# Will this change to a Trainium2 kernel pass its check?

The kernel runs 3 model parts in a row (beit, dsv2, gptneo) on the 8 cores of one Trainium2 chip. It is written with Tile and Bass and kept as a source tree under src/, which a build step joins into one file. The check builds it, runs it in the instruction-level simulator with the race detector on, and compares the outputs with a reference. The source before the change passes.

## The change

~~~diff
--- a/src/beit/attention.py
+++ b/src/beit/attention.py
@@ -4,7 +4,7 @@
 from src.common.gemm import chain
 from src.common.rows import evacuate
 from src.common.section import Section
-from src.common.types import ALU, BF
+from src.common.types import ALU, BF, CORES
 def load_bias(k, b):
     table = k.ins["beit_pos_bias"]
     for h in range(HEADS):
@@ -48,30 +48,42 @@
         h, i = units[u]
         dst = pT[h][:, :, i * 128:(i + 1) * 128]
         done["e", u] = s.on(engine, [turns[u % 2], pT[h]], lambda: evacuate(getattr(nc, engine), dst, turns[u % 2][:], nc), tickets(("T", u)))
-    def product(h):
-        last = [("e", h * TILES + i) for i in range(TILES)]
-        done["O", h] = s.pe([outs[h], b.v, pT[h]], lambda: chain(nc, outs[h][:], [(b.v[:, r, h, :], pT[h][:, r, :]) for r in range(TILES)]), tickets(*last))
-    def divide(h):
+    def product(u):
+        h, i = units[u]
+        cols = slice(i * 128, (i + 1) * 128)
+        done["O", u] = s.pe([outs[h], b.v, pT[h]], lambda: chain(nc, outs[h][:, cols], [(b.v[:, r, h, :], pT[h][:, r, cols]) for r in range(TILES)]), tickets(("e", u)))
+    def divide(h, first, last):
         mine, sums = slice(h * HEAD, (h + 1) * HEAD), slice((1 - h) * HEAD, (2 - h) * HEAD)
-        inverse = softmax.invert(k, s, total[mine, :], total, outs[h][sums, :], outs[h], tickets(("O", h)))
-        for cols, n, at in ((slice(0, FRONT), OWN_FRONT, 0), (slice(FRONT, None), OWN - OWN_FRONT, OWN_FRONT)):
-            view = lambda t, cols=cols, n=n: t[mine, cols].rearrange("p (s i) -> p s i", i=n)
-            s.dve([outs[h], total, b.mix], lambda v=view, a=at, c=n: nc.vector.tensor_tensor(b.mix[mine, :, a:a + c], v(outs[h]), v(total), ALU.mult), [inverse])
-    for step in ((score, 0), (score, 1), (score, 2), (bias, 0), (exp, 0), (bias, 1), (exp, 1), (score, 3), (bias, 2)):
-        step[0](step[1])
+        cols = slice(first * 128, last * 128)
+        inverse = softmax.invert(k, s, total[mine, cols], total, outs[h][sums, cols], outs[h], tickets(("O", h * TILES + last - 1)))
+        if first == 0:
+            move(h, mine, slice(0, FRONT), OWN_FRONT, slice(0, OWN_FRONT), slice(0, CORES), inverse)
+        for lo, hi in pieces(first, last):
+            n = OWN - OWN_FRONT
+            move(h, mine, slice(FRONT + lo * n, FRONT + hi * n), n, slice(OWN_FRONT, OWN), slice(lo, hi), inverse)
+    def move(h, mine, cols, n, at, cores, inverse):
+        view = lambda t: t[mine, cols].rearrange("p (s i) -> p s i", i=n)
+        s.dve([outs[h], total, b.mix], lambda: nc.vector.tensor_tensor(b.mix[mine, cores, at], view(outs[h]), view(total), ALU.mult), [inverse])
+    for u in range(3):
+        score(u)
+        bias(u)
+        exp(u)
+    score(3)
     for u in range(len(units)):
         turn(u)
         if u + 4 < len(units):
             score(u + 4)
-        if u + 2 < len(units):
-            exp(u + 2)
         if u + 3 < len(units):
             bias(u + 3)
-        out(u, "vector" if u % 2 else "scalar")
-        if u == TILES:
-            product(0)
-            divide(0)
-    product(1)
-    divide(1)
+            exp(u + 3)
+        if u > 0:
+            product(u - 1)
+        out(u, "scalar" if u in (3, 6) else "vector")
+    product(len(units) - 1)
+    divide(0, 0, TILES)
+    divide(1, 0, TILES)
     s.run()
+def pieces(first, last):
+    n = OWN - OWN_FRONT
+    return [(-(-(max(first * 128, FRONT) - FRONT) // n), (last * 128 - FRONT) // n)]
 
--- a/src/beit/prologue.py
+++ b/src/beit/prologue.py
@@ -1,5 +1,7 @@
 import concourse.bass as bass
+from src.beit import weights
 from src.beit.config import EPS, FRONT, J, OWN, OWN_FRONT, TILES
+from src.common.gemm import idle
 from src.common.norms import row_stats, rsqrt
 from src.common.rows import evacuate
 from src.common.types import ALU, BF, F32
@@ -10,28 +12,41 @@
     x, eng, rest = k.ins["beit_x"], k.nc.gpsimd, OWN - OWN_FRONT
     eng.dma_start(b.xo[0:OWN_FRONT, :], x[bass.ds(me * OWN_FRONT, OWN_FRONT), :])
     eng.dma_start(b.xo[OWN_FRONT:OWN, :], x[bass.ds(me * rest + FRONT, rest), :])
-def norm(k, b):
+def run(k, b):
+    bank = k.arena.ps("stat", [128, 512])
+    idle(k, bank, b.x[0][:, 0:512], 12)
+    weights.bias(k, b)
+    mv = k.arena.small("mv", [128, TILES, 2], F32)
+    rstd = k.arena.small("rstd1", [128, TILES], F32)
+    def stats(i):
+        row_stats(k, b.x[i], mv[:, i, :], k.arena.small("stats", [128, 2, 6], F32, bufs=2))
+    def scale(i):
+        rsqrt(k, rstd[:, i:i + 2], mv[:, i:i + 2, 1], EPS)
+    def apply(i):
+        k.nc.vector.tensor_scalar(b.hn[i][:], b.x[i][:], mv[:, i, 0:1], rstd[:, i:i + 1], ALU.subtract, ALU.mult)
+    stats(0)
+    stats(1)
+    scale(0)
+    stats(2)
+    apply(0)
+    apply(1)
+    stats(3)
+    scale(2)
+    weights.add_bias(k, b)
+    apply(2)
+    apply(3)
+    weights.gains(k, b)
+    for i in range(TILES):
+        turn(k, b, i)
+        if i == 1:
+            idle(k, bank, b.hn[0][:, 0:512], 4)
+def turn(k, b, i):
     nc = k.nc
-    for pair in range(TILES // 2):
-        mv = k.arena.small("mv", [128, 2, 2], F32, bufs=2)
-        rstd = k.arena.small("rstd1", [128, 2], F32, bufs=2)
-        for i in range(2):
-            stats = k.arena.small("stats", [128, 2, 6], F32, bufs=2)
-            row_stats(k, b.x[2 * pair + i], mv[:, i, :], stats)
-        rsqrt(k, rstd[:], mv[:, :, 1], EPS)
-        for i in range(2):
-            n = 2 * pair + i
-            normed = nc.vector.tensor_scalar(b.hn[n][:], b.x[n][:], mv[:, i, 0:1], rstd[:, i:i + 1], ALU.subtract, ALU.mult)
-    k.order.mark("beit rows", normed)
-def turn(k, b):
-    nc, ident = k.nc, k.consts.ident
-    for i in range(TILES):
-        ps = k.arena.ps("tr", [128, J, 128], BF)
-        cols = b.hn[i][:].rearrange("t (p j) -> t j p", j=J)
-        for j in range(J):
-            nc.tensor.transpose(ps[:, j, :], cols[:, j, :], ident[:])
-        out = b.hT[:, :, i * 128:(i + 1) * 128]
-        evacuate(nc.scalar if i % 2 else nc.vector, out, ps[:], nc)
+    ps = k.arena.ps("tr", [128, J, 128], BF)
+    cols = b.hn[i][:].rearrange("t (p j) -> t j p", j=J)
+    for j in range(J):
+        nc.tensor.transpose(ps[:, j, :], cols[:, j, :], k.consts.ident[:])
+    evacuate(nc.scalar if i % 2 else nc.vector, b.hT[:, :, i * 128:(i + 1) * 128], ps[:], nc)
 def turn_own(k, b):
     nc, ident = k.nc, k.consts.ident
     ps = k.arena.ps("tr", [128, J, OWN], BF)
--- a/src/beit/weights.py
+++ b/src/beit/weights.py
@@ -24,16 +24,17 @@
         (b.wup, [(b.wup[:], i["beit_w_up"][:, :].rearrange("(p j) n -> p j n", j=J))]),
         (b.wdown, [(b.wdown[:], i["beit_w_down"][:, :].rearrange("(p m) n -> p m n", m=M))]),
     ])
-def fold(k, b):
+def bias(k, b):
+    bias = vec(b, "b_a")
+    b.bias_ps, b.row_ps = k.arena.ps("mix", [128, 2]), k.arena.ps("gemm", [1, 128])
+    for w in range(2):
+        chain(k.nc, b.bias_ps[:, w:w + 1], [(b.wqkv[:, w, j, :], bias[:, j:j + 1]) for j in range(J)])
+    chain(k.nc, b.row_ps[:], [(bias[:, j:j + 1], b.wqkv[:, 2, j, :]) for j in range(J)])
+def add_bias(k, b):
+    k.nc.vector.tensor_tensor(b.beff[:, 0:2], b.bias_ps[:], b.cols[:, 0:2], ALU.add)
+    k.nc.vector.tensor_tensor(b.v_row[:], b.row_ps[:], b.bv_row[:], ALU.add)
+def gains(k, b):
     nc = k.nc
-    ps = k.arena.ps("stat", [128, 2])
-    row = k.arena.ps("mix", [1, 128])
-    bias = vec(b, "b_a")
-    for w in range(2):
-        chain(nc, ps[:, w:w + 1], [(b.wqkv[:, w, j, :], bias[:, j:j + 1]) for j in range(J)])
-    chain(nc, row[:], [(bias[:, j:j + 1], b.wqkv[:, 2, j, :]) for j in range(J)])
-    nc.vector.tensor_tensor(b.beff[:, 0:2], ps[:], b.cols[:, 0:2], ALU.add)
-    nc.vector.tensor_tensor(b.v_row[:], row[:], b.bv_row[:], ALU.add)
     nc.scalar.copy(b.gain[:], vec(b, "g_a"))
     slices = b.wqkv[:].rearrange("p w j n -> p j w n")
     fold_gain(k, nc.scalar, slices[:, 0:J // 2], b.gain[:, 0:J // 2], J // 2)
--- a/src/common/gemm.py
+++ b/src/common/gemm.py
@@ -4,12 +4,12 @@
         inst = nc.tensor.matmul(out, lhsT, rhs, start=first and i == 0, stop=last and i == end)
     return inst
 def warm(k, section, bank, rhs, tile, count):
-    def emit():
-        for _ in range(count):
-            inst = k.nc.tensor.matmul(bank[:, 0:rhs.shape[1]], k.consts.ident[:], rhs, start=True, stop=True)
-        return inst
     if count:
-        section.pe([bank, tile, k.consts.ident], emit)
+        section.pe([bank, tile, k.consts.ident], lambda: idle(k, bank, rhs, count))
+def idle(k, bank, rhs, count):
+    for _ in range(count):
+        inst = k.nc.tensor.matmul(bank[:, 0:rhs.shape[1]], k.consts.ident[:], rhs, start=True, stop=True)
+    return inst
 def fold_ranks(nc, out, ident, slots):
     chain(nc, out, [(ident, s) for s in slots])
 
--- a/src/dsv2/close.py
+++ b/src/dsv2/close.py
@@ -1,7 +1,7 @@
-from src.dsv2.config import J, OWN, T
+from src.dsv2.config import J, OWN
 from src.common.gemm import fold_ranks
 from src.common.rows import to_rows
-from src.common.types import ALU, BF, CORES
+from src.common.types import ALU, CORES
 def reduce(k, d, h):
     nc = k.nc
     js = slice(h * J, (h + 1) * J)
@@ -10,9 +10,9 @@
     nc.vector.tensor_tensor(d.y1T[h][:], ps[:], d.x3[:, js, :], ALU.add)
 def rows(k, d, h):
     to_rows(k, d.y1n[h], d.y1T[h], "tr", [k.nc.vector, k.nc.scalar])
-def landing(k, h):
-    return k.nc.dram_tensor(f"y1_rows{h}", [T, J * 128], BF)
-def store(k, d, h, box, rows):
-    box.gather(d.y1n[h][:], "R t d -> S (R t) d")
-    k.nc.sync.dma_start(k.outs[1][:, h * J * 128:(h + 1) * J * 128], rows[:, :])
+def send(d, h, box):
+    box.gather(d.y1n[h][:], "R t d -> S t R d")
+def store(k, d, h):
+    cols = slice(h * J * 128, (h + 1) * J * 128)
+    k.nc.sync.dma_start(k.outs[1][:, cols].rearrange("(r t) d -> t r d", t=OWN), d.rowsR[h][:])
 
--- a/src/dsv2/plan.py
+++ b/src/dsv2/plan.py
@@ -95,4 +95,5 @@
         sb = self.sb
         self.y1T = [sb("act", 27 * KB + 768 * h, [P, J, OWN], BF, f"y1T{h}") for h in range(HALVES)]
         self.y1n = [sb("act", 2 * KB * h, [OWN, J * P], BF, f"y1n{h}") for h in range(HALVES)]
+        self.rowsR = [sb("w_moe", 16 * KB * (h + 1), [OWN, CORES, J * P], BF, f"rowsR{h}") for h in range(HALVES)]
 
--- a/src/schedule.py
+++ b/src/schedule.py
@@ -35,7 +35,7 @@
         begin(k, b, d, g)
         beit(k, b, d)
         dsv2(k, d, b, g)
-        gptneo(k, g, d)
+        tail(k, d, g)
 def begin(k, b, d, g):
     b.weights()
     b.entry()
@@ -60,25 +60,23 @@
     dsv2_weights.second(k, d)
 def beit(k, b, d):
     with k.exchange.open(b.mixR[:]) as (mix,):
-        beit_prologue.turn_own(k, b)
-        beit_merge.prepare(k, b)
-        beit_prologue.norm(k, b)
-        beit_prologue.turn(k, b)
-        beit_weights.fold(k, b)
+        beit_prologue.run(k, b)
         beit_qkv.run(k, b)
         dsv2_fold.natural(k, d)
         beit_attention.run(k, b)
         beit_merge.send(b, mix)
     b.middle()
     with k.exchange.open(*(t[:] for t in b.h2R)) as h2:
+        beit_prologue.turn_own(k, b)
+        beit_merge.prepare(k, b)
         beit_weights.fold_up(k, b)
-        dsv2_fold.tables(k, d)
         beit_merge.run(k, b)
         beit_ffn.norm(k, b, h2)
     beit_close.prepare(k, b)
     b.ffn()
     with k.exchange.open(*(t[:] for t in b.partR)) as part:
         dsv2_weights.gate(k, d, after="beit h1")
+        dsv2_fold.tables(k, d)
         dsv2_fold.weights(k, d)
         beit_ffn.up(k, b)
         beit_ffn.down(k, b, part)
@@ -107,9 +105,6 @@
         dsv2_merge.reduce(k, d)
         dsv2_moe_norm.run(k, d, h3)
     behind_moe(k, d, b, g)
-    with k.exchange.open(*(t[:] for t in (*d.lastR, *d.part7R))) as boxes:
-        dsv2_moe_up.run(k, d)
-        dsv2_moe_down.run(k, d, boxes[:2], boxes[2:])
 def behind_moe(k, d, b, g):
     d.down_weights()
     g.weights()
@@ -123,26 +118,29 @@
     with k.exchange.open(d.xlR[:], rows[:, :, :]) as (xl, y0):
         dsv2_moe_norm.share_last(k, d, xl)
         beit_close.store(k, b, y0, rows)
-def gptneo(k, g, d):
-    gptneo_keys.turn(k, g)
+def tail(k, d, g):
     d.close()
     g.entry()
     g.heads()
     g.close()
-    rows = [dsv2_close.landing(k, h) for h in range(2)]
-    with k.exchange.open(*(r[:, :] for r in rows), g.partR[:]) as (y1a, y1b, y2):
+    with k.exchange.open(*(t[:] for t in (*d.lastR, *d.part7R, *d.rowsR, g.partR))) as (l0, l1, p0, p1, y1a, y1b, y2):
+        dsv2_moe_up.run(k, d)
+        dsv2_moe_down.run(k, d, (l0, l1), (p0, p1))
+        gptneo_keys.turn(k, g)
         dsv2_close.reduce(k, d, 0)
         dsv2_close.rows(k, d, 0)
-        dsv2_close.store(k, d, 0, y1a, rows[0])
+        dsv2_close.send(d, 0, y1a)
         gptneo_enter.run(k, g, d.lastR, d.xlR[:, 7])
+        dsv2_close.store(k, d, 0)
         gptneo_close.prepare(k, g)
         gptneo_qkv.run(k, g)
-        dsv2_close.reduce(k, d, 1)
         gptneo_attention.scores(k, g)
         gptneo_attention.soft(k, g)
+        dsv2_close.reduce(k, d, 1)
         gptneo_attention.mix(k, g)
         gptneo_close.project(k, g, y2)
         dsv2_close.rows(k, d, 1)
-        dsv2_close.store(k, d, 1, y1b, rows[1])
+        dsv2_close.send(d, 1, y1b)
         gptneo_close.store(k, g)
+        dsv2_close.store(k, d, 1)
 
~~~

## Review

The change moves the dsv2 MoE up and down phase into one exchange with the gptneo tail and adds rowsR tiles. How does src/schedule.py order the phases before the change?

~~~text
$ cat -n src/schedule.py | sed -n '1,80p'
1	from concourse import mybir
2	from src.beit import attention as beit_attention
3	from src.beit import close as beit_close
4	from src.beit import ffn as beit_ffn
5	from src.beit import merge as beit_merge
6	from src.beit import prologue as beit_prologue
7	from src.beit import qkv as beit_qkv
8	from src.beit import weights as beit_weights
9	from src.beit.plan import Plan as BeitPlan
10	from src.common.machine import Machine
11	from src.dsv2 import attention as dsv2_attention
12	from src.dsv2 import close as dsv2_close
13	from src.dsv2 import enter as dsv2_enter
14	from src.dsv2 import fold as dsv2_fold
15	from src.dsv2 import latent as dsv2_latent
16	from src.dsv2 import lift as dsv2_lift
17	from src.dsv2 import merge as dsv2_merge
18	from src.dsv2 import moe_down as dsv2_moe_down
19	from src.dsv2 import moe_norm as dsv2_moe_norm
20	from src.dsv2 import moe_up as dsv2_moe_up
21	from src.dsv2 import query as dsv2_query
22	from src.dsv2 import weights as dsv2_weights
23	from src.dsv2.plan import Plan as Dsv2Plan
24	from src.gptneo import attention as gptneo_attention
25	from src.gptneo import close as gptneo_close
26	from src.gptneo import enter as gptneo_enter
27	from src.gptneo import keys as gptneo_keys
28	from src.gptneo import qkv as gptneo_qkv
29	from src.gptneo import weights as gptneo_weights
30	from src.gptneo.plan import Plan as GptneoPlan
31	ORDERED = {mybir.EngineType.PE, mybir.EngineType.Activation, mybir.EngineType.DVE, mybir.EngineType.Pool}
32	def run(tc, ins, outs):
33	    with Machine(tc, ins, outs) as k, tc.manual_schedule(engines=ORDERED):
34	        b, d, g = BeitPlan(k), Dsv2Plan(k), GptneoPlan(k)
35	        begin(k, b, d, g)
36	        beit(k, b, d)
37	        dsv2(k, d, b, g)
38	        gptneo(k, g, d)
39	def begin(k, b, d, g):
40	    b.weights()
41	    b.entry()
42	    beit_prologue.load(k, b)
43	    beit_weights.vectors(k, b)
44	    beit_weights.first(k, b)
45	    b.heads()
46	    beit_attention.load_bias(k, b)
47	    k.consts.build()
48	    me = k.nc.gpsimd.partition_id()
49	    beit_prologue.load_own(k, b, me)
50	    beit_qkv.ones(k, b)
51	    beit_weights.second(k, b)
52	    d.tables()
53	    d.raw()
54	    d.attention_weights()
55	    d.moe_weights()
56	    g.vectors()
57	    dsv2_weights.vectors(k, d, me)
58	    gptneo_weights.vectors(k, g)
59	    dsv2_weights.first(k, d)
60	    dsv2_weights.second(k, d)
61	def beit(k, b, d):
62	    with k.exchange.open(b.mixR[:]) as (mix,):
63	        beit_prologue.turn_own(k, b)
64	        beit_merge.prepare(k, b)
65	        beit_prologue.norm(k, b)
66	        beit_prologue.turn(k, b)
67	        beit_weights.fold(k, b)
68	        beit_qkv.run(k, b)
69	        dsv2_fold.natural(k, d)
70	        beit_attention.run(k, b)
71	        beit_merge.send(b, mix)
72	    b.middle()
73	    with k.exchange.open(*(t[:] for t in b.h2R)) as h2:
74	        beit_weights.fold_up(k, b)
75	        dsv2_fold.tables(k, d)
76	        beit_merge.run(k, b)
77	        beit_ffn.norm(k, b, h2)
78	    beit_close.prepare(k, b)
79	    b.ffn()
80	    with k.exchange.open(*(t[:] for t in b.partR)) as part:
~~~

The printed lines show phases in order inside exchange.open blocks, with the engines PE, Activation, DVE and Pool held to manual order (line 31); the dsv2 tile placement is still unseen. Where does src/dsv2/plan.py place w_moe tiles, and which tiles share the region that rowsR would take?

~~~text
$ cat -n src/dsv2/plan.py | sed -n '1,80p'
1	from src.dsv2.config import EXPERT, HALVES, HEADS, HTILES, J, L, LAST, N, NOPE, OWN, QDIM, SHARED, T, TILES, VDIM
2	from src.common.types import BF, CORES, F32, P
3	KB = 1024
4	class Plan:
5	    def __init__(self, k):
6	        self.sb, self.small = k.arena.sb, k.arena.small
7	    def tables(self):
8	        sb = self.sb
9	        self.gains = self.small("gains", [P, 2, HALVES, J], BF)
10	        self.g_c = self.small("g_c", [P, L], BF)
11	        self.cos = self.small("cosT", [P, T], BF)
12	        self.sin = self.small("sinT", [P, T], BF)
13	        self.own_cos = sb("w_eff", 15 * KB, [P, OWN], BF, "own_cos")
14	        self.own_sin = sb("w_eff", 15 * KB + 128, [P, OWN], BF, "own_sin")
15	        self.staged = sb("w_moe", 0, [P, 2, TILES + 1, 32], BF, "staged")
16	    def natural(self):
17	        return self.sb("w_moe", KB, [P, 2, P], BF, "natural", bufs=4)
18	    def raw(self):
19	        sb = self.sb
20	        self.wq_raw = sb("w_raw", 0, [P, HALVES, J, HEADS * QDIM], BF, "wq_raw")
21	        self.wkv_raw = sb("w_raw", 12 * KB, [P, HALVES, J, L * P + 64], BF, "wkv_raw")
22	    def attention_weights(self):
23	        sb = self.sb
24	        self.wq = sb("w_eff", 0, [P, J, HEADS * QDIM], BF, "wq")
25	        self.wkv = sb("w_eff", 6 * KB, [P, J, L * P + 64], BF, "wkv")
26	        self.wlift = sb("w_att", 0, [P, L, HEADS * (NOPE + VDIM)], BF, "wlift")
27	        self.wo2 = sb("w_att", 4 * KB, [P, HEADS, N * P], BF, "wo2")
28	    def moe_weights(self):
29	        sb = self.sb
30	        self.wg = sb("w_moe", 0, [P, HALVES, J, EXPERT], BF, "wg")
31	        self.wu = sb("w_moe", 22 * KB, [P, HALVES, J, EXPERT], BF, "wu")
32	        self.wsg = sb("w_moe", 44 * KB, [P, HALVES, J, SHARED], BF, "wsg")
33	        self.wsu = sb("w_moe", 49 * KB + 512, [P, HALVES, J, SHARED], BF, "wsu")
34	    def down_weights(self):
35	        self.wd = self.sb("w_raw", 0, [P, HTILES, N * P], BF, "wd")
36	    def entry(self):
37	        sb = self.sb
38	        self.sq2 = sb("act", 24 * KB, [P, J, OWN], BF, "sq2")
39	        self.rstd2 = sb("act", 26 * KB, [P, OWN], F32, "rstd2")
40	        self.n = sb("act", 0, [P, J, OWN], BF, "n")
41	        self.nR = sb("act", KB, [P, CORES, J, OWN], BF, "nR")
42	    def latents(self):
43	        sb = self.sb
44	        self.lsq = sb("act", 26 * KB + 256, [P, L, OWN], BF, "lsq")
45	        self.lrstd = sb("act", 27 * KB + 256, [P, OWN], F32, "lrstd")
46	        self.lt = sb("act", 27 * KB + 512, [P, L, OWN], F32, "lt")
47	        self.kr = sb("act", 28 * KB + 512, [64, OWN], BF, "kr")
48	        self.krt = sb("act", 28 * KB + 640, [P, 2, OWN], F32, "krt")
49	        self.kv = sb("act", 7 * KB, [P, L + 1, OWN], BF, "kv")
50	        self.kvR = sb("act", 7 * KB + 512, [P, CORES, L + 1, OWN], BF, "kvR")
51	        self.kvC = sb("act", 12 * KB, [P, L + 1, T], BF, "kvC")
52	    def heads(self):
53	        sb = self.sb
54	        self.q = sb("act", 16 * KB, [P, HEADS, T], BF, "q")
55	        self.qr = sb("act", 17 * KB + 512, [P, T], BF, "qr")
56	        self.qrot = sb("act", 18 * KB + 256, [P, T], BF, "qrot")
57	        self.qt = sb("act", 28 * KB, [P, 2, T], F32, "qt")
58	        self.kn = sb("act", 20 * KB, [P, HEADS, T], BF, "kn")
59	        self.v2 = sb("act", 21 * KB + 512, [P, TILES, HEADS * VDIM], BF, "v2")
60	        self.total = sb("act", 33 * KB + 512, [P, T], F32, "total2")
61	        self.mix2 = sb("act", 32 * KB, [P, HEADS, T], BF, "mix2")
62	    def probs(self):
63	        return [self.sb("act", 24 * KB + 768 * i, [P, T], BF, f"p2{i}") for i in range(3)]
64	    def turned(self):
65	        return [self.sb("act", 27 * KB + 2304 * h, [P, TILES, T], BF, f"pT2{h}") for h in range(HEADS)]
66	    def merge(self):
67	        sb = self.sb
68	        self.part5 = [sb("act", 6 * KB * h, [P, CORES, J, OWN], BF, f"part5{h}") for h in range(HALVES)]
69	        self.part5R = [sb("act", (38 + 6 * h) * KB, [P, CORES, J * OWN], BF, f"part5R{h}") for h in range(HALVES)]
70	        self.x3 = sb("act", 24 * KB, [P, N, OWN], F32, "x3")
71	        self.sq3 = sb("act", 27 * KB, [P, N, OWN], BF, "sq3")
72	        self.xg = sb("act", 28 * KB + 512, [P, N, OWN], F32, "xg")
73	        self.h3 = [sb("act", 33 * KB + 512 + 768 * h, [P, J, OWN], BF, f"h3{h}") for h in range(HALVES)]
74	        self.h3R = [sb("act", (12 + 6 * h) * KB, [P, CORES, J, OWN], BF, f"h3R{h}") for h in range(HALVES)]
75	        self.rstd3 = sb("act", 10 * KB + 768, [P, OWN], F32, "rstd3")
76	    def moe(self):
77	        sb = self.sb
78	        self.hid2 = sb("act", 0, [P, HTILES, T], BF, "hid2")
79	        self.part7 = [sb("act", (38 + 6 * h) * KB, [P, CORES, J, OWN], BF, f"part7{h}") for h in range(HALVES)]
80	        self.part7R = [sb("act", (12 + 6 * h) * KB, [P, CORES, J * OWN], BF, f"part7R{h}") for h in range(HALVES)]
~~~

rowsR takes a fixed offset in w_moe, where dsv2/plan.py lines 30-31 also place wg and wu. Hazard opened: rowsR bytes in w_moe against wg, wu and gptneo tiles. Which pages in docs/ describe the shared outputs of a collective, their claim on entry and the overlap of tiles placed by offset?

~~~text
$ grep -rnE 'shared_outs|overlap|offset=' docs
(library or docs, not printed)
~~~

The docs search pointed to programming-models/02-tile.md lines 48-65 on placed tiles and 87 on writes by other cores. What does the page say of a claim through shared_outs and of a read of an older overlapped tile?

~~~text
$ cat -n docs/trainium-docs/programming-models/02-tile.md | sed -n '46,96p'
(library or docs, not printed)
~~~

The page says that the first write of a tile placed by offset waits for the last use of the tiles written earlier on those bytes; the lines read do not say when a collective claims its shared outputs. Which old tiles share the bytes of lastR, part7R and rowsR in lines 76 to 99 of the dsv2 plan?

~~~text
$ cat -n src/dsv2/plan.py | sed -n '76,100p'
76	    def moe(self):
77	        sb = self.sb
78	        self.hid2 = sb("act", 0, [P, HTILES, T], BF, "hid2")
79	        self.part7 = [sb("act", (38 + 6 * h) * KB, [P, CORES, J, OWN], BF, f"part7{h}") for h in range(HALVES)]
80	        self.part7R = [sb("act", (12 + 6 * h) * KB, [P, CORES, J * OWN], BF, f"part7R{h}") for h in range(HALVES)]
81	        self.lastp = [sb("act", 11 * KB + 256 * h, [P, J, LAST], BF, f"lastp{h}") for h in range(HALVES)]
82	        self.lastR = [sb("act", 31 * KB + 512 + 2 * KB * h, [P, CORES, J, LAST], BF, f"lastR{h}") for h in range(HALVES)]
83	    def gates(self):
84	        sb = self.sb
85	        self.grow = sb("act", 5 * KB + 512, [1, T], BF, "grow")
86	        self.gB = sb("act", 6 * KB + 512, [P, T], BF, "gB")
87	        self.gM = sb("act", 7 * KB + 512, [P, T], BF, "gM")
88	    def silu(self):
89	        return [self.sb("act", 8 * KB + 512 + 768 * i, [P, T], BF, f"sg{i}") for i in range(3)]
90	    def last(self):
91	        sb = self.sb
92	        self.xl = sb("act", 11 * KB + 512, [P, N, LAST], BF, "xl")
93	        self.xlR = sb("w_a", 32 * KB, [P, CORES, N, LAST], BF, "xlR")
94	    def close(self):
95	        sb = self.sb
96	        self.y1T = [sb("act", 27 * KB + 768 * h, [P, J, OWN], BF, f"y1T{h}") for h in range(HALVES)]
97	        self.y1n = [sb("act", 2 * KB * h, [OWN, J * P], BF, f"y1n{h}") for h in range(HALVES)]
~~~

part7R has the same offset as h3R (plan lines 74 and 80). Which tiles does src/dsv2/moe_up.py read inside the exchange, in particular h3R, wg and wu, and in which sections?

~~~text
$ cat -n src/dsv2/moe_up.py | sed -n '1,80p'
1	from src.dsv2.config import EXPERT, HALVES, HTILES, J, MIXED, OWN, SHARED, T
2	from src.common.consts import EXP_LN
3	from src.common.gemm import chain, warm
4	from src.common.section import Section
5	from src.common.types import ACT, ALU
6	WARM = 24
7	def spread_gates(k, d):
8	    nc = k.nc
9	    nc.sync.dma_start(d.grow[:], k.ins["dsv2_gates"][:, :].rearrange("t x -> x t"))
10	    ps = k.arena.ps("stat", [128, T])
11	    nc.tensor.matmul(ps[:], k.consts.ones[0:1, :], d.grow[:], start=True, stop=True)
12	    nc.scalar.copy(d.gB[:], ps[:])
13	    nc.gpsimd.memset(d.gM[:], 1.0)
14	    nc.gpsimd.tensor_copy(d.gM[0:MIXED[0], :], d.gB[0:MIXED[0], :])
15	def rows_of(tile):
16	    whole = EXPERT // 128
17	    if tile < whole:
18	        return [(0, 128, False, tile * 128)]
19	    if tile == whole:
20	        return [(0, 128, True, 0)]
21	    return [(0, MIXED[0], False, whole * 128), (MIXED[0], MIXED[1], True, SHARED - MIXED[1])]
22	def run(k, d):
23	    nc, s = k.nc, Section(k, "dsv2 moe up")
24	    gates, ups = ([k.arena.ps(g, [128, T], bank=n) for n in range(2)] for g in ("score", "gemm"))
25	    sg, done = d.silu(), {}
26	    tickets = lambda *names: [done[n] for n in names if n in done]
27	    s.uncounted("scalar", lambda: nc.scalar.preload_act_table(ACT.Silu))
28	    warm(k, s, gates[0], d.h3[1][:].rearrange("p j i -> p (j i)"), d.h3[1], WARM)
29	    def product(tile, which, half):
30	        expert, shared = ((d.wg, d.wsg), (d.wu, d.wsu))[which]
31	        ps = (gates, ups)[which][tile % 2]
32	        def emit():
33	            for row, rows, is_shared, col in rows_of(tile):
34	                w = shared if is_shared else expert
35	                out = ps[row:row + rows].rearrange("p (r i) -> p r i", i=OWN)
36	                inst = chain(nc, out, [(w[:, half, j, col:col + rows], d.h3R[half][:, :, j, :]) for j in range(J)], first=half == 0, last=half == 1)
37	            return inst
38	        done["ps", tile, which] = s.pe([ps, expert, shared, d.h3R[half]], emit, tickets(("free", tile - 2, which)))
39	    def activate(tile):
40	        used = sum(rows for _, rows, _, _ in rows_of(tile))
41	        act, gate, up = sg[tile % 3][0:used, :], gates[tile % 2], ups[tile % 2]
42	        done["free", tile, 0] = s.act([sg[tile % 3], gate], lambda: nc.scalar.activation(act, gate[0:used, :], ACT.Silu), tickets(("ps", tile, 0), ("free", tile - 3, 1)))
43	        before = tickets(("free", tile, 0))
44	        if rows_of(tile) != rows_of(EXPERT // 128):
45	            weight = d.gB if tile < EXPERT // 128 else d.gM
46	            before = [s.dve([sg[tile % 3], weight], lambda: nc.vector.tensor_tensor(act, act, weight[0:used, :], ALU.mult), before)]
47	        done["free", tile, 1] = s.dve([sg[tile % 3], up, d.hid2], lambda: nc.vector.tensor_tensor(d.hid2[0:used, tile, :], up[0:used, :], act, ALU.mult), [*before, *tickets(("ps", tile, 1))])
48	    for half in range(HALVES):
49	        for tile in range(2):
50	            for which in range(2):
51	                product(tile, which, half)
52	    for tile in range(HTILES):
53	        if tile > 1:
54	            for which in range(2):
55	                for half in range(HALVES):
56	                    product(tile, which, half)
57	        activate(tile)
58	    s.uncounted("scalar", lambda: nc.scalar.preload_act_table_set(EXP_LN))
59	    s.run()
~~~

moe_up line 36 reads h3R inside the block whose part7R has the same offset; the older wg, wu and wsg are read in moe_up too. Which bytes does the gptneo plan give partR and its other tiles, and do they meet rowsR?

~~~text
$ cat -n src/gptneo/plan.py | sed -n '1,80p'
1	from src.gptneo.config import B, HALVES, HEAD, HEADS, J, N, PAIRS, PAST
2	from src.common.types import BF, CORES, F32, P
3	KB = 1024
4	class Plan:
5	    def __init__(self, k):
6	        self.sb, self.small = k.arena.sb, k.arena.small
7	    def vectors(self):
8	        self.vecs = self.small("vecs3", [P, 3, N], BF)
9	    def weights(self):
10	        sb = self.sb
11	        self.wqkv = sb("w_a", 0, [P, 3, N, HEADS * HEAD], BF, "wqkv3")
12	        self.wo = sb("w_a", 24 * KB, [P, HEADS, N * P], BF, "wo3")
13	    def keys(self):
14	        self.k_past = self.sb("w_eff", 0, [P, PAIRS, HEAD], BF, "k_past")
15	        self.keysT = self.sb("w_eff", 8 * KB, [P, PAIRS, PAST], BF, "keysT")
16	    def values(self):
17	        self.v_past = self.sb("w_att", 0, [P, PAIRS, HEAD], BF, "v_past")
18	    def entry(self):
19	        sb = self.sb
20	        self.x = sb("act", 5 * KB + 512, [P, N, B], BF, "x3b")
21	        self.x32 = sb("act", 6 * KB, [P, N, B], F32, "x32")
22	        self.c = sb("act", 7 * KB, [P, N, B], F32, "c3")
23	        self.sq = sb("act", 8 * KB, [P, N, B], BF, "sq33")
24	        self.hT = sb("act", 9 * KB, [P, N, B], BF, "hT3")
25	        self.rstd = sb("act", 9 * KB + 512, [P, B], F32, "rstd33")
26	    def heads(self):
27	        sb, at = self.sb, 9 * KB + 576
28	        self.q32 = sb("act", at, [P, HEADS, B], F32, "q32")
29	        self.q = sb("act", at + 128, [P, HEADS, B], BF, "q3")
30	        self.prod = sb("act", at + 192, [P, PAIRS], F32, "prod")
31	        self.v = sb("act", at + 320, [P, PAIRS], F32, "v3")
32	        self.sT = sb("act", at + 448, [P, PAIRS], F32, "sT")
33	        self.pT = sb("act", at + 576, [P, PAIRS], BF, "pT3")
34	        self.pv = sb("act", at + 640, [P, PAIRS], F32, "pv")
35	        self.mix = sb("act", at + 768, [P, HEADS, B], BF, "mix3")
36	        self.s = sb("act", 29 * KB, [PAIRS, PAST + 1], F32, "s3")
37	        self.p = sb("act", 29 * KB + 544, [PAIRS, PAST + 1], BF, "p3")
38	        self.pn = sb("act", 29 * KB + 832, [PAIRS, P], BF, "pn")
39	        self.small = sb("act", 29 * KB + 1088, [PAIRS, 4], F32, "small3")
40	    def close(self):
41	        sb = self.sb
42	        self.part = sb("act", 30 * KB + 512, [P, N * B], BF, "part9")
43	        self.partR = sb("w_moe", 0, [P, CORES, N * B], BF, "part9R")
44	        self.yT = sb("act", 31 * KB, [P, N, B], BF, "y2T")
45	        self.y = sb("w_moe", 4 * KB, [B, N * P], BF, "y2n")
~~~

The gptneo plan places partR at w_moe 0 and y at 4 KB (lines 43 and 45). What values do the sizes J, N, T, OWN, HALVES, CORES, FRONT and TILES have in the source?

~~~text
$ grep -rnE '^[A-Z][A-Z0-9_, ]* = ' src
src/gptneo/config.py:2:B, D, HEAD, PAST, EPS = 16, 2048, 128, 128, 1e-5
src/gptneo/config.py:3:HEADS = 2
src/gptneo/config.py:4:PAIRS = HEADS * B
src/gptneo/config.py:5:HALVES, J = 2, 8
src/gptneo/config.py:6:N = HALVES * J
src/gptneo/config.py:7:SCALE = 0.0884
src/gptneo/config.py:8:SHARDS = {
src/gptneo/plan.py:3:KB = 1024
src/gptneo/keys.py:3:BATCH = 8
src/schedule.py:31:ORDERED = {mybir.EngineType.PE, mybir.EngineType.Activation, mybir.EngineType.DVE, mybir.EngineType.Pool}
src/common/section.py:1:ENGINES = ("tensor", "scalar", "vector")
src/common/arena.py:4:KB = 1024
src/common/arena.py:5:BANK = 2 * KB
src/common/arena.py:6:REGIONS = {
src/common/arena.py:15:BANKS = {"tr": (0, 2), "score": (2, 2), "gemm": (4, 2), "mix": (6, 1), "stat": (7, 1)}
src/common/stream.py:1:RING = 4
src/common/rows.py:2:J = 8
src/common/consts.py:2:MASKED = -1.0e30
src/common/consts.py:3:EXP_LN = "natural_log_exp_and_others"
src/common/exchange.py:2:GROUPS = [list(range(8))]
src/common/types.py:2:BF = mybir.dt.bfloat16
src/common/types.py:3:F32 = mybir.dt.float32
src/common/types.py:4:ACT = mybir.ActivationFunctionType
src/common/types.py:5:ALU = mybir.AluOpType
src/common/types.py:6:AXIS = mybir.AxisListType
src/common/types.py:7:P = 128
src/common/types.py:8:CORES = 8
src/common/types.py:9:ALL8 = ("core_a", "core_b", "hbm")
src/beit/config.py:2:T, D, HEAD, EPS = 512, 1024, 64, 1e-6
src/beit/config.py:3:HEADS = 2
src/beit/config.py:4:J = D // 128
src/beit/config.py:5:TILES = T // 128
src/beit/config.py:6:HID = 512
src/beit/config.py:7:M = HID // 128
src/beit/config.py:8:SCALE = 0.125
src/beit/config.py:9:FRONT = 128
src/beit/config.py:10:OWN, OWN_FRONT = 64, 16
src/beit/config.py:11:SHARDS = {
src/beit/plan.py:3:KB = 1024
src/beit/weights.py:5:VECS = ("g_a", "b_a", "b_o", "ls_a", "g_m", "b_m", "b_down", "ls_m")
(66 lines in all)
~~~

rowsR spans w_moe 16-48 KB (two of 16 KB), gptneo partR 0-4 KB and y 4-8 KB, so those do not meet. Which loops, units, tiles and banks does the beit attention use before line 48, and how do exp, bias, turn and score take their tickets?

~~~text
$ cat -n src/beit/attention.py | sed -n '1,78p'
1	import concourse.bass as bass
2	from src.beit.config import FRONT, HEAD, HEADS, OWN, OWN_FRONT, TILES
3	from src.common import softmax
4	from src.common.gemm import chain
5	from src.common.rows import evacuate
6	from src.common.section import Section
7	from src.common.types import ALU, BF
8	def load_bias(k, b):
9	    table = k.ins["beit_pos_bias"]
10	    for h in range(HEADS):
11	        src = table[h:h + 1, :]
12	        skewed = bass.AP(tensor=src.tensor, offset=src.offset, ap=[[1, 128], [1, 896]])
13	        k.nc.sync.dma_start(b.raw_bias[:, h, :], skewed)
14	def flip_bias(k, b):
15	    for h in range(HEADS):
16	        for half in range(2):
17	            cols = slice(448 * half, 448 * (half + 1))
18	            ps = k.arena.ps("score", [128, 448])
19	            k.nc.tensor.matmul(ps[:], k.consts.flip[:], b.raw_bias[:, h, cols], start=True, stop=True)
20	            k.nc.scalar.copy(b.bias[:, h, cols], ps[:])
21	def run(k, b):
22	    nc, s = k.nc, Section(k, "beit attention")
23	    units = [(h, i) for h in range(HEADS) for i in range(TILES)]
24	    scores = [k.arena.ps(g, [128, 512], bank=n) for g in ("score", "gemm") for n in range(2)]
25	    turns = [k.arena.ps("tr", [128, TILES, 128], BF, bank=n) for n in range(2)]
26	    outs = [k.arena.ps("mix", [128, 512], bank=0), k.arena.ps("stat", [128, 512], bank=0)]
27	    neg, p, low, total = b.score()
28	    pT = b.turned()
29	    done = {}
30	    tickets = lambda *names: [done[n] for n in names if n in done]
31	    def score(u):
32	        h, i = units[u]
33	        rows, ps = slice(h * HEAD, (h + 1) * HEAD), scores[u % 4]
34	        done["S", u] = s.pe([ps, b.qT, b.kT], lambda: nc.tensor.matmul(ps[:], b.qT[rows, i * 128:(i + 1) * 128], b.kT[rows, :], start=True, stop=True), tickets(("a", u - 4)))
35	    def bias(u):
36	        h, i = units[u]
37	        at = 384 - 128 * i
38	        done["a", u] = s.dve([scores[u % 4], b.bias, neg[u % 3], low], lambda: softmax.add_max(k, neg[u % 3][:], scores[u % 4][:], b.bias[:, h, at:at + 512], low[:, u:u + 1]), tickets(("S", u), ("x", u - 3)))
39	    def exp(u):
40	        done["x", u] = s.act([neg[u % 3], p[u % 3], low], lambda: softmax.exp_negated(k, p[u % 3][:], neg[u % 3][:], low[:, u:u + 1]), tickets(("a", u), ("T", u - 3)))
41	    def turn(u):
42	        def emit():
43	            for r in range(TILES):
44	                inst = nc.tensor.transpose(turns[u % 2][:, r, :], p[u % 3][:, r * 128:(r + 1) * 128], k.consts.ident[:])
45	            return inst
46	        done["T", u] = s.pe([turns[u % 2], p[u % 3], k.consts.ident], emit, tickets(("x", u), ("e", u - 2)))
47	    def out(u, engine):
48	        h, i = units[u]
49	        dst = pT[h][:, :, i * 128:(i + 1) * 128]
50	        done["e", u] = s.on(engine, [turns[u % 2], pT[h]], lambda: evacuate(getattr(nc, engine), dst, turns[u % 2][:], nc), tickets(("T", u)))
51	    def product(h):
52	        last = [("e", h * TILES + i) for i in range(TILES)]
53	        done["O", h] = s.pe([outs[h], b.v, pT[h]], lambda: chain(nc, outs[h][:], [(b.v[:, r, h, :], pT[h][:, r, :]) for r in range(TILES)]), tickets(*last))
54	    def divide(h):
55	        mine, sums = slice(h * HEAD, (h + 1) * HEAD), slice((1 - h) * HEAD, (2 - h) * HEAD)
56	        inverse = softmax.invert(k, s, total[mine, :], total, outs[h][sums, :], outs[h], tickets(("O", h)))
57	        for cols, n, at in ((slice(0, FRONT), OWN_FRONT, 0), (slice(FRONT, None), OWN - OWN_FRONT, OWN_FRONT)):
58	            view = lambda t, cols=cols, n=n: t[mine, cols].rearrange("p (s i) -> p s i", i=n)
59	            s.dve([outs[h], total, b.mix], lambda v=view, a=at, c=n: nc.vector.tensor_tensor(b.mix[mine, :, a:a + c], v(outs[h]), v(total), ALU.mult), [inverse])
60	    for step in ((score, 0), (score, 1), (score, 2), (bias, 0), (exp, 0), (bias, 1), (exp, 1), (score, 3), (bias, 2)):
61	        step[0](step[1])
62	    for u in range(len(units)):
63	        turn(u)
64	        if u + 4 < len(units):
65	            score(u + 4)
66	        if u + 2 < len(units):
67	            exp(u + 2)
68	        if u + 3 < len(units):
69	            bias(u + 3)
70	        out(u, "vector" if u % 2 else "scalar")
71	        if u == TILES:
72	            product(0)
73	            divide(0)
74	    product(1)
75	    divide(1)
76	    s.run()
~~~

Each score, bias, exp, turn and out ticket of units 0 to 7 in the new attention order is already set when it is looked up. Which beit tiles do middle, ffn and entry lay over xo, x and the tiles of turn_own?

~~~text
$ cat -n src/beit/plan.py | sed -n '1,80p'
1	from src.beit.config import HEADS, HID, J, M, OWN, T, TILES
2	from src.common.types import BF, CORES, F32, P
3	KB = 1024
4	class Plan:
5	    def __init__(self, k):
6	        self.sb, self.small = k.arena.sb, k.arena.small
7	    def weights(self):
8	        sb = self.sb
9	        self.wqkv = sb("w_a", 0, [P, 3, J, P], BF, "wqkv")
10	        self.wo = sb("w_a", 6 * KB, [P, CORES, J * P], BF, "wo")
11	        self.wup = sb("w_a", 22 * KB, [P, J, HID], BF, "wup")
12	        self.wdown = sb("w_a", 30 * KB, [P, M, J * P], BF, "wdown")
13	        self.vecs = self.small("vecs", [P, 8, J], BF)
14	        self.cols = self.small("cols", [P, 3 + M], BF)
15	        self.beff = self.small("beff", [P, 3 + M], F32)
16	        self.bv_row = self.small("bv_row", [1, P], BF)
17	        self.v_row = self.small("v_row", [1, P], BF)
18	        self.gain = self.small("gain", [P, J], F32)
19	    def entry(self):
20	        sb = self.sb
21	        self.x = [sb("act", 2 * KB * i, [P, J * P], BF, f"x{i}") for i in range(TILES)]
22	        self.hn = [sb("act", 8 * KB + 2 * KB * i, [P, J * P], BF, f"hn{i}") for i in range(TILES)]
23	        self.hT = sb("act", 16 * KB, [P, J, T], BF, "hT")
24	        self.xo = sb("act", 41 * KB, [OWN, J * P], BF, "xo")
25	        self.xoT = sb("act", 47 * KB, [P, J, OWN], F32, "xoT")
26	    def heads(self):
27	        sb = self.sb
28	        self.qT = sb("act", 24 * KB, [P, T], BF, "qT")
29	        self.kT = sb("act", 25 * KB, [P, T], BF, "kT")
30	        self.v = sb("act", 33 * KB + 512, [P, TILES, HEADS, P], BF, "v")
31	        self.bias = sb("act", 27 * KB, [P, HEADS, 896], BF, "bias")
32	        self.raw_bias = sb("act", 37 * KB, [P, HEADS, 896], BF, "raw_bias")
33	        self.mix = sb("act", 45 * KB, [P, CORES, OWN], BF, "mix")
34	        self.mixR = sb("act", 46 * KB, [P, CORES, OWN], BF, "mixR")
35	    def score(self):
36	        sb = self.sb
37	        s = [sb("act", (16 + 2 * i) * KB, [P, T], F32, f"s{i}") for i in range(3)]
38	        p = [sb("act", 30 * KB + 512 + KB * i, [P, T], BF, f"p{i}") for i in range(3)]
39	        sums = sb("act", 22 * KB, [P, T], F32, "sums")
40	        return s, p, self.small("low", [P, HEADS * TILES], F32), sums
41	    def turned(self):
42	        return [self.sb("act", (37 + 4 * h) * KB, [P, TILES, T], BF, f"pT{h}") for h in range(HEADS)]
43	    def middle(self):
44	        sb = self.sb
45	        self.x1 = sb("act", 28 * KB, [P, J, OWN], F32, "x1")
46	        self.c = sb("act", 30 * KB, [P, J, OWN], F32, "c")
47	        self.sq = sb("act", 32 * KB, [P, J, OWN], BF, "sq")
48	        self.x1b = sb("act", 33 * KB, [P, J, OWN], BF, "x1b")
49	        self.rstd = sb("act", 49 * KB, [P, OWN], F32, "rstd")
50	        self.h2 = [sb("act", 34 * KB + 512 * i, [P, J // 2, OWN], BF, f"h2{i}") for i in range(2)]
51	        self.h2R = [sb("act", 4 * KB * i, [P, CORES, J // 2, OWN], BF, f"h2R{i}") for i in range(2)]
52	    def ffn(self):
53	        sb = self.sb
54	        self.hid = sb("act", 8 * KB, [P, M, T], BF, "hid")
55	        half = J // 2
56	        self.part = [sb("act", (12 + 4 * i) * KB, [P, CORES, half, OWN], BF, f"part{i}") for i in range(2)]
57	        self.partR = [sb("act", (20 + 4 * i) * KB, [P, CORES, half * OWN], BF, f"partR{i}") for i in range(2)]
58	    def close(self):
59	        sb = self.sb
60	        self.y0T = sb("act", 35 * KB, [P, J, OWN], BF, "y0T")
61	        self.y0n = sb("act", 36 * KB, [OWN, J * P], BF, "y0n")
~~~

xo lies at act 41-43 KB (line 24), pT1 at 37+4=41 to 45 KB (line 42; 4*512*2 bytes is 4 KB). The change moves turn_own behind attention, which writes pT1. Which engine reads xo in turn_own?

~~~text
$ cat -n src/beit/prologue.py | sed -n '1,50p'
1	import concourse.bass as bass
2	from src.beit.config import EPS, FRONT, J, OWN, OWN_FRONT, TILES
3	from src.common.norms import row_stats, rsqrt
4	from src.common.rows import evacuate
5	from src.common.types import ALU, BF, F32
6	def load(k, b):
7	    for i in range(TILES):
8	        k.nc.sync.dma_start(b.x[i][:], k.ins["beit_x"][i * 128:(i + 1) * 128, :])
9	def load_own(k, b, me):
10	    x, eng, rest = k.ins["beit_x"], k.nc.gpsimd, OWN - OWN_FRONT
11	    eng.dma_start(b.xo[0:OWN_FRONT, :], x[bass.ds(me * OWN_FRONT, OWN_FRONT), :])
12	    eng.dma_start(b.xo[OWN_FRONT:OWN, :], x[bass.ds(me * rest + FRONT, rest), :])
13	def norm(k, b):
14	    nc = k.nc
15	    for pair in range(TILES // 2):
16	        mv = k.arena.small("mv", [128, 2, 2], F32, bufs=2)
17	        rstd = k.arena.small("rstd1", [128, 2], F32, bufs=2)
18	        for i in range(2):
19	            stats = k.arena.small("stats", [128, 2, 6], F32, bufs=2)
20	            row_stats(k, b.x[2 * pair + i], mv[:, i, :], stats)
21	        rsqrt(k, rstd[:], mv[:, :, 1], EPS)
22	        for i in range(2):
23	            n = 2 * pair + i
24	            normed = nc.vector.tensor_scalar(b.hn[n][:], b.x[n][:], mv[:, i, 0:1], rstd[:, i:i + 1], ALU.subtract, ALU.mult)
25	    k.order.mark("beit rows", normed)
26	def turn(k, b):
27	    nc, ident = k.nc, k.consts.ident
28	    for i in range(TILES):
29	        ps = k.arena.ps("tr", [128, J, 128], BF)
30	        cols = b.hn[i][:].rearrange("t (p j) -> t j p", j=J)
31	        for j in range(J):
32	            nc.tensor.transpose(ps[:, j, :], cols[:, j, :], ident[:])
33	        out = b.hT[:, :, i * 128:(i + 1) * 128]
34	        evacuate(nc.scalar if i % 2 else nc.vector, out, ps[:], nc)
35	def turn_own(k, b):
36	    nc, ident = k.nc, k.consts.ident
37	    ps = k.arena.ps("tr", [128, J, OWN], BF)
38	    cols = b.xo[:].rearrange("t (p j) -> t j p", j=J)
39	    for j in range(J):
40	        nc.tensor.transpose(ps[:, j, :], cols[:, j, :], ident[:OWN, :OWN])
41	    nc.scalar.copy(b.xoT[:], ps[:])
~~~

turn_own reads xo by PE transposes (prologue.py lines 38-40). What do the docs say happens when a tile's first write must wait for a read that an engine in manual order issues only later: a deadlock at the build or a read of overwritten bytes?

~~~text
$ grep -rnE 'Deadlock detected|manual_schedule\(|manual_schedule`' docs/trainium-docs/programming-models
(library or docs, not printed)
~~~

The search in 02-tile.md pointed to line 206: a slot freed only by a later instruction of the same ordered engine stops the compile as a deadlock. Does the check of the changed kernel stop that way for pT1 against xo?

## Verdict

1. The change moves turn_own from before norm (schedule.py line 63) to behind beit_attention.run.
2. xo is [64, 1024] bf16 at act 41 KB (beit/plan.py line 24), so 41-43 KB. pT1 is 37+4=41 KB for 4*512*2 bytes (line 42), so 41-45 KB. load_own fills xo before attention. Before, the PE transposes of xo preceded the pT1 writes, and the slot wait was met.
3. Now the out copies write pT1 from unit 4 on; the last use of xo is the transposes in prologue.py lines 38-40. PE is in ORDERED (schedule.py line 31), and those transposes stand behind the attention products, which wait for the out tickets. This is likely a cycle over PE and the engines of the out copies; 02-tile.md line 206 states the refusal, in a manual schedule, for a slot that one instruction needs and a later one of the same engine alone frees, and it likely comes here too. It weighs most and likely fires: deadlock.
4. rowsR takes w_moe 16-48 KB, partR 0-4 KB and y 4-8 KB. These are disjoint; rowsR waits for the wg, wu and wsg reads in moe_up, as part7R already waits for h3R. Likely safe.
5. Attention tickets are all set before use; pieces(0, 4) gives (0, 8), the old columns.
6. Open: the stat bank under gains, and merge.prepare after middle.

Forecast: deadlock.

## The check

~~~text
tile_stack_beit_dsv2_gptneo.py: 45 modules, 1551 lines
E   concourse.bass_interp.DeadlockException: Deadlock detected!
E   Tile wd_1606 (needed by I-2837, InstRemoteWaitInc from src/common/stream.py:11) is waiting for a slot of tag 'wd@45056' of pool 'arena' (bufs=1); live tiles on the bytes of that tag's free slots: wkv_raw_225, wq_raw_224.
E   Tile wqkv3_1607 (needed by I-2847, InstRemoteWaitInc from src/common/stream.py:11) is waiting for a slot of tag 'wqkv3@6144' of pool 'arena' (bufs=1); live tiles on the bytes of that tag's free slots: wo_103, wup_104.
E   Tile v_past_1611 (needed by I-2852, InstRemoteWaitInc from src/common/stream.py:11) is waiting for a slot of tag 'v_past@92160' of pool 'arena' (bufs=1); live tiles on the bytes of that tag's free slots: wlift_228, wo2_229.
E   Tile wo3_1608 (needed by I-2857, InstRemoteWaitInc from src/common/stream.py:11) is waiting for a slot of tag 'wo3@30720' of pool 'arena' (bufs=1); live tiles on the bytes of that tag's free slots: wdown_105, wup_104.
E   Tile wg_230 (needed by I-2736, InstRemoteWaitInc from src/common/stream.py:11) is waiting for a slot of tag 'wg@104448' of pool 'arena' (bufs=1); live tiles on the bytes of that tag's free slots: natural_455, natural_459, natural_463, natural_467.
E   Tile pT1_488 (needed by I-2717, InstRemoteWaitInc from src/common/section.py:31) is waiting for a slot of tag 'pT1@202752' of pool 'arena' (bufs=1); live tiles on the bytes of that tag's free slots: xo_121.
E   If tiles on the same bytes must be live at the same time, give one of them other bytes, for example with offset= or a larger ring window.
Core 0 deadlocked waiting for tile slot wd_1606 (space=SB, bytes=3670016, tag=Some("wd@45056_arena_95")) in I-2837
Core 0 deadlocked waiting for tile slot wqkv3_1607 (space=SB, bytes=3145728, tag=Some("wqkv3@6144_arena_95")) in I-2847
Core 0 deadlocked waiting for tile slot v_past_1611 (space=SB, bytes=1048576, tag=Some("v_past@92160_arena_95")) in I-2852
Core 0 deadlocked waiting for tile slot wo3_1608 (space=SB, bytes=1048576, tag=Some("wo3@30720_arena_95")) in I-2857
Core 0 deadlocked waiting for tile slot wg_230 (space=SB, bytes=2883584, tag=Some("wg@104448_arena_95")) in I-2736
Core 0 deadlocked waiting for tile slot pT1_488 (space=SB, bytes=524288, tag=Some("pT1@202752_arena_95")) in I-2717
(cores stuck: [0]; every core's waits and its program are in check.log)
1 failed
~~~

## Finding the cause

The run confirmed that: pT1 waits for a slot held by xo; the other named waits are likely behind it. Before xo gets other bytes, what does merge.prepare read and write, which the change moved with turn_own behind middle, and who reads xoT afterwards?

~~~text
$ cat -n src/beit/merge.py | sed -n '1,45p'
1	from src.beit.config import J, OWN
2	from src.beit.weights import vec
3	from src.common.gemm import chain
4	from src.common.norms import across
5	from src.common.types import ALU, CORES, F32
6	def prepare(k, b):
7	    nc = k.nc
8	    tmp = k.arena.small("tmp", [128, J], F32)
9	    nc.gpsimd.tensor_tensor(tmp[:], vec(b, "b_o"), vec(b, "ls_a"), ALU.mult)
10	    nc.gpsimd.tensor_tensor(b.xoT[:], b.xoT[:], across(tmp[:], OWN), ALU.add)
11	def send(b, box):
12	    box.scatter(b.mix[:], "R p S i -> S p R i")
13	def run(k, b):
14	    nc = k.nc
15	    ps = k.arena.ps("gemm", [128, J, OWN])
16	    cols = b.wo[:].rearrange("p r (q j) -> p r j q", j=J)
17	    for j in range(J):
18	        chain(nc, ps[:, j, :], [(cols[:, r, j, :], b.mixR[:, r, :]) for r in range(CORES)])
19	    nc.vector.tensor_tensor(b.x1[:], ps[:], across(vec(b, "ls_a"), OWN), ALU.mult)
20	    x1 = nc.vector.tensor_tensor(b.x1[:], b.x1[:], b.xoT[:], ALU.add)
21	    nc.scalar.copy(b.x1b[:], b.x1[:])
22	    k.order.mark("beit merged", x1)
~~~

In merge.py, prepare reads xoT, adds the product of b_o and ls_a and writes xoT on Pool; run reads xoT on DVE. Which lines of src/ place a tile in w_eff or write wq and wkv, so that the 2 KB at its start can be judged free from load_own until turn_own has read xo?

~~~text
$ grep -rnE '"w_eff"|d\.wq\b|d\.wkv\b|k_past|keysT|fold\.weights|"act", 26 |"act", 3[5-7] ' src
src/gptneo/config.py:10:    "gptneo_k_past": (None, ALL8, None, None), "gptneo_v_past": (None, ALL8, None, None),
src/gptneo/plan.py:14:        self.k_past = self.sb("w_eff", 0, [P, PAIRS, HEAD], BF, "k_past")
src/gptneo/plan.py:15:        self.keysT = self.sb("w_eff", 8 * KB, [P, PAIRS, PAST], BF, "keysT")
src/gptneo/attention.py:9:            nc.tensor.matmul(ps[:, h, b:b + 1], g.keysT[:, b * HEADS + h, :], g.q[:, h, b:b + 1], start=True, stop=True)
src/gptneo/weights.py:7:    k.stream.load([(g.k_past, [(g.k_past[:], k.ins["gptneo_k_past"][:, :, :, :].rearrange("b h s e -> s (b h) e"))])], after)
src/gptneo/keys.py:9:            nc.tensor.transpose(ps[:, n, :], g.k_past[:, i * BATCH + n, :], k.consts.ident[:])
src/gptneo/keys.py:10:        nc.scalar.copy(g.keysT[:, i * BATCH:(i + 1) * BATCH, :], ps[:])
src/schedule.py:80:        dsv2_fold.weights(k, d)
src/common/arena.py:10:    "w_eff": (74 * KB, 16 * KB),
src/beit/plan.py:32:        self.raw_bias = sb("act", 37 * KB, [P, HEADS, 896], BF, "raw_bias")
src/beit/plan.py:60:        self.y0T = sb("act", 35 * KB, [P, J, OWN], BF, "y0T")
src/beit/plan.py:61:        self.y0n = sb("act", 36 * KB, [OWN, J * P], BF, "y0n")
src/dsv2/latent.py:8:    cols = d.wkv[:, :, 0:LAT].rearrange("p j (q l) -> p j l q", l=L)
src/dsv2/latent.py:11:    chain(nc, ps[0:64, L, :], [(d.wkv[:, j, LAT:], d.n[:, j, :]) for j in range(J)])
src/dsv2/query.py:8:        chain(nc, ps[:], [(d.wq[:, j, h * NOPE:(h + 1) * NOPE], d.nR[:, :, j, :]) for j in range(J)])
src/dsv2/query.py:11:    chain(nc, ps[:], [(d.wq[:, j, HEADS * NOPE:], d.nR[:, :, j, :]) for j in range(J)])
src/dsv2/plan.py:13:        self.own_cos = sb("w_eff", 15 * KB, [P, OWN], BF, "own_cos")
src/dsv2/plan.py:14:        self.own_sin = sb("w_eff", 15 * KB + 128, [P, OWN], BF, "own_sin")
src/dsv2/plan.py:24:        self.wq = sb("w_eff", 0, [P, J, HEADS * QDIM], BF, "wq")
src/dsv2/plan.py:25:        self.wkv = sb("w_eff", 6 * KB, [P, J, L * P + 64], BF, "wkv")
src/dsv2/plan.py:39:        self.rstd2 = sb("act", 26 * KB, [P, OWN], F32, "rstd2")
src/dsv2/plan.py:44:        self.lsq = sb("act", 26 * KB + 256, [P, L, OWN], BF, "lsq")
src/dsv2/fold.py:5:    for raw, eff in ((d.wkv_raw, d.wkv), (d.wq_raw, d.wq)):
~~~

The lines place own_cos, own_sin, wq, wkv, k_past and keysT in w_eff. Does gains in src/beit/weights.py allocate a PSUM tile in the stat bank while the idle matmuls of prologue.run still use theirs?

~~~text
$ cat -n src/beit/weights.py | sed -n '1,60p'
1	from src.beit.config import J, M
2	from src.common.gemm import chain
3	from src.common.norms import fold_gain
4	from src.common.types import ALU
5	VECS = ("g_a", "b_a", "b_o", "ls_a", "g_m", "b_m", "b_down", "ls_m")
6	def vec(b, name):
7	    return b.vecs[:, VECS.index(name), :]
8	def vectors(k, b):
9	    i = k.ins
10	    for n, name in enumerate(VECS):
11	        engine = k.nc.scalar if n < 2 else k.nc.gpsimd
12	        engine.dma_start(b.vecs[:, n, :], i["beit_" + name][:].rearrange("(p j) -> p j", j=J))
13	    for n, name in enumerate(("b_q", "b_k")):
14	        k.nc.scalar.dma_start(b.cols[:, n:n + 1], i["beit_" + name][:].unsqueeze(1))
15	    k.nc.scalar.dma_start(b.bv_row[:], i["beit_b_v"][:].unsqueeze(0))
16	    k.nc.gpsimd.dma_start(b.cols[:, 3:3 + M], i["beit_b_up"][:].rearrange("(p m) -> p m", m=M))
17	def first(k, b):
18	    for n, name in enumerate(("w_q", "w_k", "w_v")):
19	        k.nc.sync.dma_start(b.wqkv[:, n], k.ins["beit_" + name][:, :].rearrange("(p j) n -> p j n", j=J))
20	def second(k, b):
21	    i = k.ins
22	    k.stream.load([
23	        (b.wo, [(b.wo[:], i["beit_w_o"][:, :].rearrange("(r p) n -> p r n", p=128))]),
24	        (b.wup, [(b.wup[:], i["beit_w_up"][:, :].rearrange("(p j) n -> p j n", j=J))]),
25	        (b.wdown, [(b.wdown[:], i["beit_w_down"][:, :].rearrange("(p m) n -> p m n", m=M))]),
26	    ])
27	def bias(k, b):
28	    bias = vec(b, "b_a")
29	    b.bias_ps, b.row_ps = k.arena.ps("mix", [128, 2]), k.arena.ps("gemm", [1, 128])
30	    for w in range(2):
31	        chain(k.nc, b.bias_ps[:, w:w + 1], [(b.wqkv[:, w, j, :], bias[:, j:j + 1]) for j in range(J)])
32	    chain(k.nc, b.row_ps[:], [(bias[:, j:j + 1], b.wqkv[:, 2, j, :]) for j in range(J)])
33	def add_bias(k, b):
34	    k.nc.vector.tensor_tensor(b.beff[:, 0:2], b.bias_ps[:], b.cols[:, 0:2], ALU.add)
35	    k.nc.vector.tensor_tensor(b.v_row[:], b.row_ps[:], b.bv_row[:], ALU.add)
36	def gains(k, b):
37	    nc = k.nc
38	    nc.scalar.copy(b.gain[:], vec(b, "g_a"))
39	    slices = b.wqkv[:].rearrange("p w j n -> p j w n")
40	    fold_gain(k, nc.scalar, slices[:, 0:J // 2], b.gain[:, 0:J // 2], J // 2)
41	    fold_gain(k, nc.vector, slices[:, J // 2:], vec(b, "g_a")[:, J // 2:], J // 2)
42	def fold_up(k, b):
43	    nc = k.nc
44	    ps = k.arena.ps("stat", [128, M])
45	    cols = b.wup[:].rearrange("p j (q m) -> p j m q", m=M)
46	    for m in range(M):
47	        chain(nc, ps[:, m:m + 1], [(cols[:, j, m, :], vec(b, "b_m")[:, j:j + 1]) for j in range(J)])
48	    nc.vector.tensor_tensor(b.beff[:, 3:3 + M], ps[:], b.cols[:, 3:3 + M], ALU.add)
49	    fold_gain(k, nc.vector, b.wup[:], vec(b, "g_m"), J)
~~~

The lines of gains allocate no PSUM tile. check.log holds the full waits: which of them end at I-2717 (pT1) and I-2736 (wg)?

~~~text
$ grep -rnE 'xo_121|natural_455|wg_230|I-2736|I-2717' check.log
2:Core 0, ins I-2718, InstRemoteWaitInc from src/common/section.py:31 deadlocked waiting for instruction I-2717, InstRemoteWaitInc from src/common/section.py:31 to start in instruction I-2718
22:Core 0, ins I-2728, InstNoOp from src/common/section.py:31 deadlocked waiting for instruction I-2717, InstRemoteWaitInc from src/common/section.py:31 to start in instruction I-2728
33:Core 0, ins I-490, BassTileCriticalSection from src/common/section.py:31 deadlocked waiting for instruction I-2717, InstRemoteWaitInc from src/common/section.py:31 to start in instruction I-490
61:Core 0, ins I-659, InstRemoteWaitInc from src/common/section.py:31 deadlocked waiting for instruction I-2717, InstRemoteWaitInc from src/common/section.py:31 to complete in instruction I-659
814:Core 0, ins I-2737, InstNoOp from src/common/stream.py:11 deadlocked waiting for instruction I-2736, InstRemoteWaitInc from src/common/stream.py:11 to start in instruction I-2737
819:Core 0, ins I-849, BassTileCriticalSection from src/common/stream.py:11 deadlocked waiting for instruction I-2736, InstRemoteWaitInc from src/common/stream.py:11 to start in instruction I-849
821:Core 0, ins I-852, InstRemoteWaitInc from src/common/stream.py:11 deadlocked waiting for instruction I-2736, InstRemoteWaitInc from src/common/stream.py:11 to complete in instruction I-852
1573:Core 0, ins I-1198, InstRemoteDMABroadcastHostgenTriggerAnt from src/common/exchange.py:20 deadlocked waiting for instruction I-2717, InstRemoteWaitInc from src/common/section.py:31 to start in instruction I-1198
2617:Core 0, ins I-1676, InstRemoteDMABroadcastHostgenTriggerAnt from src/common/exchange.py:20 deadlocked waiting for instruction I-2736, InstRemoteWaitInc from src/common/stream.py:11 to start in instruction I-1676
6075:Core 0, ins I-2633, InstTensorCopy from src/common/rows.py:15 deadlocked waiting for instruction I-2736, InstRemoteWaitInc from src/common/stream.py:11 to start in instruction I-2633
6131:Core 0, ins I-2643, InstTensorCopy from src/common/rows.py:15 deadlocked waiting for instruction I-2736, InstRemoteWaitInc from src/common/stream.py:11 to start in instruction I-2643
7849:Core 0, ins I-2668, BassTilePoolBoundary (release boundary of pool arena) from src/common/arena.py:26 deadlocked waiting for instruction I-2736, InstRemoteWaitInc from src/common/stream.py:11 to complete in instruction I-2668
7910:Core 0, ins I-2668, BassTilePoolBoundary (release boundary of pool arena) from src/common/arena.py:26 deadlocked waiting for instruction I-2717, InstRemoteWaitInc from src/common/section.py:31 to complete in instruction I-2668
10195:Core 0 deadlocked waiting for tile slot wg_230 (space=SB, bytes=2883584, tag=Some("wg@104448_arena_95")) in instruction I-2736
10196:Core 0 deadlocked waiting for tile slot pT1_488 (space=SB, bytes=524288, tag=Some("pT1@202752_arena_95")) in instruction I-2717
[cut]
~~~

The lines found in check.log show waits that end at I-2717 (pT1) and I-2736 (wg); the readers of the natural tiles that wg waits for stand behind attention on PE. fold_gain was not read. w_eff below 15 KB holds wq, wkv, k_past and keysT only. Does xo at w_eff 0 let the kernel pass?

The message says that pT1_488 waits for a slot whose bytes xo_121 still holds. src/beit/plan.py line 24 puts xo at act 41-43 KB, and line 42 puts pT1 at 41-45 KB. load_own fills xo first. The change moved turn_own from before norm to behind attention in schedule.py. Attention writes pT1 in its section by the out copies on ACT and DVE, so I-2717 of section.py:31 waits for the last use of xo, the transposes in turn_own. PE is in ORDERED and issues these after the section, so neither can start. The wait of wg for the natural tiles is likely a consequence: their readers in tables stand on PE behind the same section. The waits for wd, wqkv3, wo3 and v_past likewise name tiles with later readers.

~~~diff
--- a/src/beit/plan.py
+++ b/src/beit/plan.py
@@ -21,7 +21,7 @@
         self.x = [sb("act", 2 * KB * i, [P, J * P], BF, f"x{i}") for i in range(TILES)]
         self.hn = [sb("act", 8 * KB + 2 * KB * i, [P, J * P], BF, f"hn{i}") for i in range(TILES)]
         self.hT = sb("act", 16 * KB, [P, J, T], BF, "hT")
-        self.xo = sb("act", 41 * KB, [OWN, J * P], BF, "xo")
+        self.xo = sb("w_eff", 0, [OWN, J * P], BF, "xo")
         self.xoT = sb("act", 47 * KB, [P, J, OWN], F32, "xoT")
     def heads(self):
         sb = self.sb
~~~

The scheduler likely finds no cycle: xo at w_eff 0-2 KB shares bytes with wq, first written by fold.weights after turn_own. The kernel then likely runs to the end and passes; the remaining risk is a second wait at wg, whose load is traced before the readers of the natural tiles.

~~~text
tile_stack_beit_dsv2_gptneo.py: 45 modules, 1551 lines
Relative error of output 0 in the simulator: 3.499e-03
Relative error of output 1 in the simulator: 6.154e-03
Relative error of output 2 in the simulator: 6.750e-03
1 passed
~~~

## Why

In src/beit/plan.py the changed kernel kept xo at act 41-43 KB, inside the 41-45 KB of pT1, while src/schedule.py moved turn_own, whose PE transposes read xo, behind beit_attention.run, whose out copies write pT1. Tile's scheduler stopped the build: pT1_488, needed by I-2717, waited for bytes on which xo_121 was live, and check.log shows critical section I-490 waiting for I-2717 to start. The transposes were written behind attention on PE, which ORDERED lists. Moving only xo, to w_eff 0, let the kernel pass; the other five named slot waits went with that edit, though no run tried them apart. In these runs, xo and pT1 on shared bytes held with the transposes written before attention and failed with them written after it, while separate bytes held with the later order.

Read before the verdict: src/schedule.py:1-80, src/dsv2/plan.py:1-80, docs/trainium-docs/programming-models/02-tile.md:46-96, src/dsv2/plan.py:76-100, src/dsv2/moe_up.py:1-80, src/gptneo/plan.py:1-80, src/beit/attention.py:1-78, src/beit/plan.py:1-80, src/beit/prologue.py:1-50.
